# Will this change to a Trainium2 kernel pass its check?

The kernel runs 3 model parts in a row (whispe, codegen350, persimmon) on the 8 cores of one Trainium2 chip. It is written with Tile and Bass and kept as a source tree under src/, which a build step joins into one file. The check builds it, runs it in the instruction-level simulator with the race detector on, and compares the outputs with a reference. The source before the change passes.

## The change

~~~diff
--- a/src/codegen350/finish.py
+++ b/src/codegen350/finish.py
@@ -12,7 +12,7 @@
         nc.tensor.matmul(ps[rows, :], lhsT=kit.consts.pick3[: Y0 + 1, rows], rhs=live.y0[: Y0 + 1, cols], start=True, stop=False)
         for t in range(2):
             fold = kit.consts.fold[:, t * OWN : (t + 1) * OWN]
-            nc.tensor.matmul(ps[rows, :], lhsT=fold, rhs=live.got[j][:, t, cols], start=False, stop=t == 1)
+            live.gate3 = nc.tensor.matmul(ps[rows, :], lhsT=fold, rhs=live.got[j][:, t, cols], start=False, stop=t == 1)
         live.sum.append(ps)
 def keep(kit, j, n):
     rows, cols = slice(j * OWN, (j + 1) * OWN), slice(n * COLS, (n + 1) * COLS)
--- a/src/codegen350/flow.py
+++ b/src/codegen350/flow.py
@@ -10,32 +10,38 @@
 from src.common.planner import SP, Op
 from src.persimmon import enter as enter3
 from src.persimmon.merge import Merge
+from src.whispe import finish as finish1
 WEIGHTS = 25.0
 def run(kit):
     kit.arena.stage("codegen350.run")
-    with Channel(kit, buffers(kit) + enter3.buffers(kit), 3) as channel:
+    with Channel(kit, finish1.buffers(kit) + buffers(kit) + enter3.buffers(kit), 4) as channel:
         planner.emit(ops(kit, channel), {**attend.SHAPE.pools()})
 def ops(kit, channel):
     live = kit.live
     live.hid, live.mix = kit.sb("codegen350.hid"), kit.sb("codegen350.mix")
     turn = Turn(kit)
     out = turn.ops(0)
-    gate = Op(SP, 0.0, lambda: kit.stream.pump(8, gate=live.gate2), out[:1])
+    def behind():
+        kit.stream.pump(4, gate=live.gate2)
+        finish1.send(kit, channel, live.gate2)
+        finish1.store(kit)
+    gate = Op(SP, 0.0, behind, out[:1])
     span = lambda j: (j * BLOCK, BLOCK)
     keys, first = qkv.Turned(kit, attend.SHAPE, qkv.K, 0, TOKENS), qkv.Turned(kit, attend.SHAPE, qkv.Q, *span(FIRST))
     last, values = qkv.Turned(kit, attend.SHAPE, qkv.Q, *span(LAST)), qkv.Values(kit, attend.SHAPE, qkv.V, 0, TOKENS)
-    out += [gate] + keys.ops(0, turn.puts) + first.ops(1, turn.puts) + values.ops(4, turn.puts) + last.ops(6, turn.puts)
+    out += [gate] + keys.ops(0, turn.puts) + first.ops(1, turn.puts) + values.ops(4, turn.puts) + last.ops(20, turn.puts)
     one, zero = attend.block(kit, FIRST), attend.block(kit, LAST)
+    ups = [Up(kit, FIRST), Up(kit, LAST)]
+    downs = [Down(kit, j, channel) for j in (FIRST, LAST)]
+    enter = enter3.Enter(kit, channel)
     out += one.ops(2, [values.last], keys.puts + first.puts)
-    out += zero.ops(8, [values.last], keys.puts + last.puts)
-    ups = [Up(kit, FIRST), Up(kit, LAST)]
-    out += ups[0].ops(9, 0.0, None, one.exps + zero.exps, turn.puts)
-    downs = [Down(kit, j, channel) for j in (FIRST, LAST)]
+    out += ups[0].ops(9, 0.0, None, one.exps, turn.puts)
     out += downs[0].ops(11, 0.0, ups[0].gelus + [one.last])
-    out += ups[1].ops(20, 0.25, ups[0], (), ())
-    enter = enter3.Enter(kit, channel)
     out += enter.ops(12, downs[0].sent)
-    out += downs[1].ops(22, 0.25, ups[1].gelus + [zero.last])
+    out += zero.ops(20, [values.last], keys.puts + last.puts, ups[0].gelus)
+    out += ups[1].ops(24, 0.1, ups[0], zero.exps, ())
+    out += downs[1].ops(26, 0.1, ups[1].gelus + [zero.last])
+    out.append(Op(SP, 0.0, lambda: kit.stream.pump(4, gate=live.gate3), [enter.total]))
     out += Merge(kit).ops(18, WEIGHTS, [enter.sent])
     return out
 
--- a/src/codegen350/up.py
+++ b/src/codegen350/up.py
@@ -1,8 +1,7 @@
 from src.codegen350.config import HIDDEN, HT
 from src.common.dims import ACTF, BLOCK, KT, P
-from src.common.planner import ACT, PE, Op, act, pe
+from src.common.planner import ACT, PE, TABLE, Op, act, pe
 BANKS = (6, 7)
-TABLE = 1.3
 class Up:
     def __init__(self, kit, j):
         self.kit, self.j, self.ps = kit, j, {}
--- a/src/common/heads.py
+++ b/src/common/heads.py
@@ -1,6 +1,6 @@
 from dataclasses import dataclass
 from src.common.dims import ALU, BF16, BLOCK, COLS, HEAD, P
-from src.common.planner import ACT, DVE, NET, PE, Op, act, dve, pe
+from src.common.planner import ACT, DVE, NET, PE, TABLE, Op, act, dve, pe
 from src.common.softmax import EXTRA, divide, exp, max_to_row, row_max
 PITCH = HEAD + 2
 STEPS = BLOCK // P
@@ -106,11 +106,15 @@
         self.turned = self.kit.ps(self.a.name + ".keys", self.a.keys, (P, STEPS, P), dtype=BF16)
         for i in range(STEPS):
             self.kit.nc.tensor.transpose(self.turned[:, i, :], self.rows[:, i, :], self.kit.consts.eye)
-    def ops(self, rank, values=(), queries=()):
+    def ops(self, rank, values=(), queries=(), table=()):
         out, sums = [], []
         self.exps = []
         for h, u in enumerate(self.units):
             mine, ex = u.ops(rank + h, queries)
+            if table and h == 0:
+                ex[0].cost += TABLE
+            for op in ex:
+                op.after += list(table)
             self.exps += ex
             n = sum(self.a.seen(STEPS * self.j + i) // P for i in range(STEPS))
             first = [sums[0]] if h else []
--- a/src/common/planner.py
+++ b/src/common/planner.py
@@ -2,6 +2,7 @@
 from dataclasses import dataclass, field
 PE, ACT, DVE, POOL, SP, NET = "PE", "ACT", "DVE", "POOL", "SP", "NET"
 HOP = 0.08
+TABLE = 1.3
 def pe(*columns):
     return sum(n / 1950 + 0.01 for n in columns)
 def act(n, count=1):
--- a/src/common/softmax.py
+++ b/src/common/softmax.py
@@ -12,7 +12,7 @@
     nc = kit.nc
     nc.vector.reciprocal(rec[:], total)
     nc.vector.tensor_tensor(out, mixed, rec[:].to_broadcast(list(mixed.shape)), ALU.mult)
-def prepare(kit, name, memset, other=None):
+def operands(kit, name, memset):
     live = kit.live
     live.q = [kit.sb(f"{name}.q{h}") for h in range(2)]
     live.k = [kit.sb(f"{name}.k{h}") for h in range(2)]
@@ -20,7 +20,8 @@
     for t in (live.q, live.k):
         memset(t[0][HEAD:P, :], 0.0)
         memset(t[1][0:HEAD, :], 0.0)
+def ones(kit, memset):
     for h, at in enumerate(EXTRA):
-        (other or memset)(live.k[h][at : at + 1, :], 1.0)
-    (other or memset)(live.v[:, :, :, HEAD : HEAD + 1], 1.0)
+        memset(kit.live.k[h][at : at + 1, :], 1.0)
+    memset(kit.live.v[:, :, :, HEAD : HEAD + 1], 1.0)
 
--- a/src/persimmon/enter.py
+++ b/src/persimmon/enter.py
@@ -22,7 +22,7 @@
         self.kit.nc.gpsimd.tensor_copy(y1[LO:HI, WIDTH:IN], y1[LO:HI, :WIDTH])
     def ops(self, rank, got):
         norm, n = self.norm, self.n
-        total = Op(PE, pe(*[COLS] * 6), lambda: finish2.run(self.kit, FIRST), [got], rank)
+        total = self.total = Op(PE, pe(*[COLS] * 6), lambda: finish2.run(self.kit, FIRST), [got], rank)
         stats = Op(DVE, 1.5, lambda: norm.stats([self.part(0), self.part(1)]), [total], rank)
         root = Op(POOL, 0.75, norm.root, [stats], rank)
         centers = [Op(DVE, dve(COLS), lambda: norm.center(n[LO:HI, :COLS], self.part(0)), [root], rank)]
--- a/src/persimmon/flow.py
+++ b/src/persimmon/flow.py
@@ -5,31 +5,35 @@
 from src.common.exchange import Channel
 from src.persimmon import down, enter, finish, up
 from src.persimmon.config import HT, IN
-from src.whispe import finish as finish1
-LAST_WAIT = 10
+LAST_WAIT = 8
+EARLY = 3
+LAG = 2
 def run(kit):
     kit.arena.stage("persimmon.up")
     chunks = IN // COLS
-    outs = finish1.buffers(kit) + finish2.buffers(kit) + finish.buffers(kit)
-    with Channel(kit, outs, 2 * chunks + 2) as channel:
+    outs = finish2.buffers(kit) + finish.buffers(kit)
+    with Channel(kit, outs, 2 * chunks + 1) as channel:
         enter.turn(kit)
         for m in range(HT):
             up.run(kit, m)
-            if m == 0:
-                finish1.send(kit, channel, kit.live.gate3)
-                finish1.store(kit)
-        finish2.run(kit, LAST)
-        for n in range(2):
-            finish2.keep(kit, LAST, n)
-        finish2.send(kit, channel)
-        finish2.store(kit)
+            if m == EARLY:
+                output2(kit, channel)
         kit.arena.stage("persimmon.down")
         for n in range(chunks):
             down.run(kit, n, channel)
-            if n:
-                finish.run(kit, n - 1)
-                finish.store(kit, n - 1, channel)
-        warm.matmuls(kit, 1, LAST_WAIT)
-        finish.run(kit, chunks - 1)
-        finish.store(kit, chunks - 1, channel)
+            if n >= LAG:
+                close(kit, n - LAG, channel)
+        for n in range(chunks - LAG, chunks):
+            if n == chunks - 1:
+                warm.matmuls(kit, 1, LAST_WAIT)
+            close(kit, n, channel)
+def output2(kit, channel):
+    finish2.run(kit, LAST)
+    for n in range(2):
+        finish2.keep(kit, LAST, n)
+    finish2.send(kit, channel)
+    finish2.store(kit)
+def close(kit, n, channel):
+    finish.run(kit, n)
+    finish.store(kit, n, channel)
 
--- a/src/persimmon/up.py
+++ b/src/persimmon/up.py
@@ -6,9 +6,7 @@
         live.hid3 = kit.sb("persimmon.hid")
     ps = kit.ps("persimmon.up", BANKS, (P, BLOCK))
     for k in range(KT):
-        mm = nc.tensor.matmul(ps[:], lhsT=live.w[:, k, m * P : (m + 1) * P], rhs=live.ng[:, k, :], start=k == 0, stop=k == KT - 1)
-        if m == k == 0:
-            live.gate3 = mm
+        nc.tensor.matmul(ps[:], lhsT=live.w[:, k, m * P : (m + 1) * P], rhs=live.ng[:, k, :], start=k == 0, stop=k == KT - 1)
     r = kit.sb("persimmon.r")
     nc.scalar.activation(r[:], ps[:], ACTF.Relu, bias=live.bias[:, m : m + 1])
     nc.vector.tensor_tensor(live.hid3[:, m, :], r[:], r[:], ALU.mult)
--- a/src/schedule.py
+++ b/src/schedule.py
@@ -16,7 +16,7 @@
     *vecs.bufs("vecs2", FIRST, LAST),
     Buf("warm.act", (P, 1), F32, FIRST, LAST),
     Buf("y0", (config.ROWS + 1, WIDTH), BF16, FIRST, LAST),
-    Buf("y0all", (config.ROWS, CORES, WIDTH), BF16, plan3.UP, LAST),
+    Buf("y0all", (config.ROWS, CORES, WIDTH), BF16, plan2.RUN, plan2.RUN),
     Buf("y1", (config2.ROWS + 1, config3.IN), BF16, FIRST, LAST),
     Buf("y1all", (config2.ROWS, CORES, WIDTH), BF16, plan3.UP, LAST),
 ]
--- a/src/whispe/begin.py
+++ b/src/whispe/begin.py
@@ -20,9 +20,8 @@
     out_proj.load(kit)
     kit.stream.pump(AHEAD - 4)
 def run(kit, first, channel):
-    softmax.prepare(kit, "whispe", kit.nc.vector.memset, kit.nc.gpsimd.memset)
+    softmax.operands(kit, "whispe", kit.nc.vector.memset)
     ops = [Op(PE, 0.4, lambda: first.turn(0), ready=5.5, rank=1.5)]
-    ops += [Op(POOL, 1.1, lambda t=t: out_proj.own_rows(kit, t), rank=30, patience=1.0, ready=18.0) for t in range(TILES)]
     queries, keys, values = [], [], []
     for j in range(BLOCKS):
         block = norm_a.Block(kit, j)
@@ -32,5 +31,11 @@
         queries.append(q[1:])
         keys += k[1:]
         values += v
+        roots = block.roots
+    ones = Op(POOL, 1.6, lambda: softmax.ones(kit, kit.nc.gpsimd.memset), list(roots), 25)
+    ops.append(ones)
+    for t in range(TILES):
+        ops.append(Op(POOL, 1.1 if t else 6.0, lambda t=t: out_proj.own_rows(kit, t), [ones], 30))
+    keys.append(ones)
     planner.emit(ops + attend.ops(kit, channel, queries, keys, values), attend.SHAPE.pools())
 
--- a/src/whispe/flow.py
+++ b/src/whispe/flow.py
@@ -23,7 +23,8 @@
     out_proj.keep(kit)
 def mlp(kit):
     kit.arena.stage("whispe.ffn")
-    softmax.prepare(kit, "codegen350", kit.nc.gpsimd.memset)
+    softmax.operands(kit, "codegen350", kit.nc.gpsimd.memset)
+    softmax.ones(kit, kit.nc.gpsimd.memset)
     with Channel(kit, enter2.buffers(kit), 1) as channel:
         ffn.run(kit)
         kit.stream.pump(3)
--- a/src/whispe/norm_a.py
+++ b/src/whispe/norm_a.py
@@ -34,6 +34,7 @@
             out, center = [last], Op(DVE, 0.5, lambda: norm.center(n, x), [], rank)
         root = Op(POOL, 0.75, norm.root, [last], rank)
         center.after = [root]
+        self.root = root
         self.flipped = Op(PE, 0.9, self.flip, [center], rank)
         return out + [root, center, self.flipped]
 class Block:
@@ -54,6 +55,7 @@
     def ops(self, needs):
         out = [op for t in self.tiles for op in t.ops()]
         flips = [t.flipped for t in self.tiles]
+        self.roots = [t.root for t in self.tiles]
         self.puts = [Op(DVE if k // 4 else ACT, dve(BLOCK) if k // 4 else act(BLOCK), lambda k=k: self.put(k), flips + needs, PER * self.j + 1) for k in range(KT)]
         return out + self.puts
 
--- a/src/whispe/out_proj.py
+++ b/src/whispe/out_proj.py
@@ -8,13 +8,14 @@
     live = kit.live
     live.xo, live.hi, live.lo = kit.sb("whispe.xo"), kit.sb("whispe.hi"), kit.sb("whispe.lo")
     live.y0, live.y1 = kit.sb("y0"), kit.sb("y1")
-    live.pid = kit.nc.gpsimd.partition_id()
-    kit.nc.gpsimd.memset(live.y1[0:OWN, WIDTH:], 0.0)
 def load(kit):
     live, sync = kit.live, kit.nc.sync
+    kit.nc.vector.memset(live.y1[0:OWN, WIDTH:], 0.0)
     for tile, at, name in ((live.xo, ROWS, "whispe_b_o"), (live.hi, ROWS, "whispe_b_down"), (live.y0, ROWS, "codegen350_b_down"), (live.y1, 2 * OWN, "persimmon_b_down")):
         kit.stream.fetch(tile, [(tile[at : at + 1, :], kit.ins[name].rearrange("(o c) -> o c", o=1))], sync)
 def own_rows(kit, t):
+    if t == 0:
+        kit.live.pid = kit.nc.gpsimd.partition_id()
     rows = kit.ins["whispe_x"][bass.ds(kit.live.pid * HALF + t * P, HALF), :]
     kit.nc.gpsimd.dma_start(out=kit.live.xo[t * HALF : (t + 1) * HALF, :], in_=rows)
 def residual(kit):
~~~

## Review

No result has been printed yet. This call asks how the old src/codegen350/flow.py ordered gate, enter, Merge and the channel.

~~~text
$ cat -n src/codegen350/flow.py | sed -n '1,40p'
1	from src.codegen350 import attend, qkv
2	from src.codegen350.down import Down, buffers
3	from src.codegen350.config import TOKENS
4	from src.codegen350.enter import Turn
5	from src.codegen350.flow_dims import FIRST, LAST
6	from src.codegen350.up import Up
7	from src.common import planner
8	from src.common.dims import BLOCK
9	from src.common.exchange import Channel
10	from src.common.planner import SP, Op
11	from src.persimmon import enter as enter3
12	from src.persimmon.merge import Merge
13	WEIGHTS = 25.0
14	def run(kit):
15	    kit.arena.stage("codegen350.run")
16	    with Channel(kit, buffers(kit) + enter3.buffers(kit), 3) as channel:
17	        planner.emit(ops(kit, channel), {**attend.SHAPE.pools()})
18	def ops(kit, channel):
19	    live = kit.live
20	    live.hid, live.mix = kit.sb("codegen350.hid"), kit.sb("codegen350.mix")
21	    turn = Turn(kit)
22	    out = turn.ops(0)
23	    gate = Op(SP, 0.0, lambda: kit.stream.pump(8, gate=live.gate2), out[:1])
24	    span = lambda j: (j * BLOCK, BLOCK)
25	    keys, first = qkv.Turned(kit, attend.SHAPE, qkv.K, 0, TOKENS), qkv.Turned(kit, attend.SHAPE, qkv.Q, *span(FIRST))
26	    last, values = qkv.Turned(kit, attend.SHAPE, qkv.Q, *span(LAST)), qkv.Values(kit, attend.SHAPE, qkv.V, 0, TOKENS)
27	    out += [gate] + keys.ops(0, turn.puts) + first.ops(1, turn.puts) + values.ops(4, turn.puts) + last.ops(6, turn.puts)
28	    one, zero = attend.block(kit, FIRST), attend.block(kit, LAST)
29	    out += one.ops(2, [values.last], keys.puts + first.puts)
30	    out += zero.ops(8, [values.last], keys.puts + last.puts)
31	    ups = [Up(kit, FIRST), Up(kit, LAST)]
32	    out += ups[0].ops(9, 0.0, None, one.exps + zero.exps, turn.puts)
33	    downs = [Down(kit, j, channel) for j in (FIRST, LAST)]
34	    out += downs[0].ops(11, 0.0, ups[0].gelus + [one.last])
35	    out += ups[1].ops(20, 0.25, ups[0], (), ())
36	    enter = enter3.Enter(kit, channel)
37	    out += enter.ops(12, downs[0].sent)
38	    out += downs[1].ops(22, 0.25, ups[1].gelus + [zero.last])
39	    out += Merge(kit).ops(18, WEIGHTS, [enter.sent])
40	    return out
~~~

The diff adds costs and after lists to Op objects. This call asks how src/common/planner.py orders the operations of each engine and what it does with after, ready, rank and patience.

~~~text
$ cat -n src/common/planner.py | sed -n '1,56p'
1	from collections import defaultdict
2	from dataclasses import dataclass, field
3	PE, ACT, DVE, POOL, SP, NET = "PE", "ACT", "DVE", "POOL", "SP", "NET"
4	HOP = 0.08
5	def pe(*columns):
6	    return sum(n / 1950 + 0.01 for n in columns)
7	def act(n, count=1):
8	    return count * (0.2 + n * 0.00083)
9	def dve(n, count=1):
10	    return count * (0.08 + n * 0.00104)
11	def net(megabytes):
12	    return 3.5 + 3 * megabytes
13	@dataclass(eq=False)
14	class Op:
15	    engine: str
16	    cost: float
17	    emit: object
18	    after: list = field(default_factory=list)
19	    rank: float = 0.0
20	    patience: float = 0.0
21	    pool: str = None
22	    frees: list = field(default_factory=list)
23	    ready: float = 0.0
24	def order(ops, pools):
25	    end, busy, takes, freed_by = {}, defaultdict(float), defaultdict(list), {}
26	    for op in ops:
27	        for taker in op.frees:
28	            freed_by[taker] = op
29	    left, out = list(ops), []
30	    def start(op):
31	        if any(a not in end for a in op.after):
32	            return None
33	        at = max([busy[op.engine], op.ready] + [end[a] + (HOP if a.engine != op.engine else 0.0) for a in op.after])
34	        if op.pool and len(takes[op.pool]) >= pools[op.pool]:
35	            last = freed_by[takes[op.pool][-pools[op.pool]]]
36	            if last not in end:
37	                return None
38	            at = max(at, end[last] + HOP)
39	        return at
40	    while left:
41	        starts = [(at + op.patience, op.rank, at, i) for i, op in enumerate(left) if (at := start(op)) is not None]
42	        assert starts, "the stage's work waits for itself"
43	        _, _, at, i = min(starts)
44	        op = left.pop(i)
45	        end[op] = busy[op.engine] = at + op.cost
46	        if op.pool:
47	            takes[op.pool].append(op)
48	        out.append((at, op))
49	    out.sort(key=lambda x: x[0])
50	    return out, max(end.values())
51	def emit(ops, pools):
52	    ordered, length = order(ops, pools)
53	    for _, op in ordered:
54	        op.emit()
55	    print("PLAN", len(ops), round(length, 1), [round(at, 1) for at, op in ordered if op.engine == NET])
56	    return length
~~~

src/common/planner.py emits in order of planned start and asserts when nothing can start. Hazards named: after += on shared lists, pool slots held by late exps. This call asks how heads.py builds after lists, pools and frees.

~~~text
$ cat -n src/common/heads.py | sed -n '1,80p'
1	from dataclasses import dataclass
2	from src.common.dims import ALU, BF16, BLOCK, COLS, HEAD, P
3	from src.common.planner import ACT, DVE, NET, PE, Op, act, dve, pe
4	from src.common.softmax import EXTRA, divide, exp, max_to_row, row_max
5	PITCH = HEAD + 2
6	STEPS = BLOCK // P
7	@dataclass(frozen=True)
8	class Shape:
9	    name: str
10	    tokens: int
11	    causal: bool
12	    scale: float
13	    scores: tuple
14	    keys: tuple
15	    mixed: int
16	    row: int
17	    def seen(self, t):
18	        return (t + 1) * P if self.causal else self.tokens
19	    def chunks(self, j):
20	        n = [self.seen(STEPS * j + i) for i in range(STEPS)]
21	        out = [[(i, 0, min(COLS, n[i]))] for i in range(STEPS)]
22	        rest = [(i, COLS, n[i] - COLS) for i in range(STEPS) if n[i] > COLS]
23	        return out + ([rest] if rest else [])
24	    def pools(self):
25	        return {"scores": len(self.scores), "keys": len(self.keys), "row": 1, "mixed": 1}
26	class Unit:
27	    def __init__(self, kit, a, j, h):
28	        self.kit, self.a, self.j, self.h = kit, a, j, h
29	        self.neg, self.ps, self.tiles = kit.sb(a.name + ".neg"), {}, {}
30	        self.chunks = a.chunks(j)
31	        split = len(self.chunks) > STEPS
32	        self.part = [kit.sb(a.name + ".max") for _ in range(2)] if split else [self.neg]
33	        self.pairs = a.seen(STEPS * j + 1) // (2 * P)
34	    def score(self, c):
35	        kit, a, nc, live = self.kit, self.a, self.kit.nc, self.kit.live
36	        ps = self.ps[c] = kit.ps(a.name + ".scores", a.scores, (P, COLS))
37	        for at, (i, first, n) in enumerate(self.chunks[c]):
38	            t = STEPS * self.j + i
39	            out, lhs = ps[:, at * n : (at + 1) * n], live.q[self.h][:, t * P : (t + 1) * P]
40	            nc.tensor.matmul(out, lhsT=lhs, rhs=live.k[self.h][:, first : first + n], start=True, stop=not a.causal, skip_group_check=True)
41	            if a.causal:
42	                nc.tensor.matmul(out[:, n - P :], lhsT=kit.consts.eye, rhs=kit.consts.mask, start=False, stop=True, skip_group_check=True)
43	    def max(self, c):
44	        i, _, n = self.chunks[c][0]
45	        m = len(self.chunks[c])
46	        row_max(self.kit, self.part[c // STEPS][:, i : i + m], self.ps[c][:, : m * n].rearrange("p (m n) -> p m n", m=m))
47	    def combine(self):
48	        self.kit.nc.vector.tensor_tensor(self.neg[:], self.part[0][:], self.part[1][:], ALU.min)
49	    def row(self):
50	        at = EXTRA[self.h]
51	        self.ps["row"] = self.kit.ps(self.a.name + ".row", [self.a.row], (P, BLOCK))
52	        for i in range(STEPS):
53	            max_to_row(self.kit, self.ps["row"][at : at + 1, i * P : (i + 1) * P], self.neg[:, i : i + 1], self.kit.consts.eye)
54	    def copy(self):
55	        at, j = EXTRA[self.h], self.j
56	        self.kit.nc.scalar.copy(self.kit.live.q[self.h][at : at + 1, j * BLOCK : (j + 1) * BLOCK], self.ps["row"][at : at + 1, :])
57	    def keys(self, pair):
58	        kit, a, j, nc, live = self.kit, self.a, self.j, self.kit.nc, self.kit.live
59	        ps = self.ps["keys", pair] = kit.ps(a.name + ".keys", a.keys, (P, 2, BLOCK))
60	        edge = a.causal and pair == j
61	        for i in range(2):
62	            t, c = 2 * pair + i, i * P if edge else 0
63	            rhs = live.q[self.h][:, j * BLOCK + c : (j + 1) * BLOCK]
64	            nc.tensor.matmul(ps[:, i, c:], lhsT=live.k[self.h][:, t * P : (t + 1) * P], rhs=rhs, start=True, stop=not edge, skip_group_check=True)
65	            if edge:
66	                nc.tensor.matmul(ps[:, i, c : c + P], lhsT=kit.consts.mask, rhs=kit.consts.eye, start=False, stop=True, skip_group_check=True)
67	    def exp(self, pair):
68	        kit, a, ps = self.kit, self.a, self.ps["keys", pair]
69	        p = self.tiles[pair] = kit.sb(a.name + ".p")
70	        if a.causal and pair == self.j:
71	            for i in range(2):
72	                exp(kit, p[:, i, i * P :], ps[:, i, i * P :], a.scale)
73	        else:
74	            exp(kit, p[:], ps[:], a.scale)
75	    def sums(self, block):
76	        a, h = self.a, self.h
77	        for i in range(STEPS):
78	            n = a.seen(STEPS * self.j + i) // P
79	            for t in range(n):
80	                lhs, rhs = self.tiles[t // 2][:, t % 2, i * P : (i + 1) * P], self.kit.live.v[:, t, h, : HEAD + 1]
~~~

The rest of src/common/heads.py holds the ops method that the diff changes. This call asks which lists each Unit and Block operation takes, and what the added gelus of the first Up do to them.

~~~text
$ cat -n src/common/heads.py | sed -n '81,125p'
81	                self.kit.nc.tensor.matmul(block.mixed[:, i, h, : HEAD + 1], lhsT=lhs, rhs=rhs, start=t == 0, stop=t == n - 1)
82	    def ops(self, rank, needs):
83	        cols = [sum(n for _, _, n in c) for c in self.chunks]
84	        score = [Op(PE, pe(n), lambda c=c: self.score(c), list(needs), rank, pool="scores") for c, n in enumerate(cols)]
85	        top = [Op(DVE, dve(n), lambda c=c: self.max(c), [score[c]], rank, frees=[score[c]]) for c, n in enumerate(cols)]
86	        if len(self.part) > 1:
87	            top.append(Op(DVE, 0.15, self.combine, list(top), rank))
88	        row = Op(PE, pe(P, P), self.row, list(top), rank, pool="row")
89	        copy = Op(ACT, act(BLOCK), self.copy, [row], rank, frees=[row])
90	        keys = [Op(PE, pe(BLOCK, BLOCK), lambda p=p: self.keys(p), [copy], rank, pool="keys") for p in range(self.pairs)]
91	        ex = [Op(ACT, act(2 * BLOCK), lambda p=p: self.exp(p), [keys[p]], rank, frees=[keys[p]]) for p in range(self.pairs)]
92	        return score + top + [row, copy] + keys + ex, ex
93	class Block:
94	    def __init__(self, kit, a, j, send=None, put=None):
95	        self.kit, self.a, self.j, self.send, self.put = kit, a, j, send, put
96	        self.units = [Unit(kit, a, j, h) for h in range(2)]
97	    def open(self):
98	        self.mixed, self.rows = self.kit.ps(self.a.name + ".mixed", [self.a.mixed], (P, STEPS, 2, PITCH)), self.kit.sb(self.a.name + ".rows")
99	        self.units[0].sums(self)
100	    def divide(self):
101	        groups = lambda ap: ap.rearrange("p i h e -> p (i h) e")
102	        mixed = self.mixed[:]
103	        out = self.rows[:].rearrange("p i (h e) -> p (i h) e", h=2)
104	        divide(self.kit, out, groups(mixed[:, :, :, :HEAD]), groups(mixed[:, :, :, HEAD : HEAD + 1]), self.kit.sb(self.a.name + ".rec"))
105	    def turn(self):
106	        self.turned = self.kit.ps(self.a.name + ".keys", self.a.keys, (P, STEPS, P), dtype=BF16)
107	        for i in range(STEPS):
108	            self.kit.nc.tensor.transpose(self.turned[:, i, :], self.rows[:, i, :], self.kit.consts.eye)
109	    def ops(self, rank, values=(), queries=()):
110	        out, sums = [], []
111	        self.exps = []
112	        for h, u in enumerate(self.units):
113	            mine, ex = u.ops(rank + h, queries)
114	            self.exps += ex
115	            n = sum(self.a.seen(STEPS * self.j + i) // P for i in range(STEPS))
116	            first = [sums[0]] if h else []
117	            sums.append(Op(PE, n * 0.035, (lambda: self.units[1].sums(self)) if h else self.open, ex + list(values) + first, rank + h, pool=None if h else "mixed"))
118	            out += mine + [sums[-1]]
119	        div = Op(DVE, 0.6, self.divide, list(sums), rank + 1, frees=[sums[0]])
120	        if self.send:
121	            self.last = Op(NET, 0.0, lambda: self.send(self.j, self.rows), [div], rank + 1)
122	            return out + [div, self.last]
123	        turn = Op(PE, pe(P, P), self.turn, [div], rank + 1, pool="keys")
124	        self.last = Op(ACT, act(BLOCK), lambda: self.put(self.j, self.turned), [turn], rank + 1, frees=[turn])
125	        return out + [div, turn, self.last]
~~~

src/common/heads.py copies needs per score but holds sums on ex plus values. This call asks which banks src/codegen350/up.py takes, and which after lists order it against row and mixed.

~~~text
$ cat -n src/codegen350/up.py | sed -n '1,29p'
1	from src.codegen350.config import HIDDEN, HT
2	from src.common.dims import ACTF, BLOCK, KT, P
3	from src.common.planner import ACT, PE, Op, act, pe
4	BANKS = (6, 7)
5	TABLE = 1.3
6	class Up:
7	    def __init__(self, kit, j):
8	        self.kit, self.j, self.ps = kit, j, {}
9	    def matmuls(self, m, part):
10	        kit, b = self.kit, m // 2
11	        w = kit.stream.get("codegen350.up").rearrange("p (k c) -> p k c", c=HIDDEN)
12	        if m % 2 == part == 0:
13	            self.ps[b] = kit.ps("codegen350.up", [BANKS[b]], (P, 2, BLOCK))
14	        for k in range(part * KT // 2, (part + 1) * KT // 2):
15	            rhs = kit.live.h[:, k, self.j * BLOCK : (self.j + 1) * BLOCK]
16	            kit.nc.tensor.matmul(self.ps[b][:, m % 2, :], lhsT=w[:, k, m * P : (m + 1) * P], rhs=rhs, start=k == 0, stop=k == KT - 1)
17	    def gelu(self, m):
18	        out, bias = self.kit.live.hid[:, m, self.j, :], self.kit.vecs.col("codegen350_b_up", m)
19	        self.kit.nc.scalar.activation(out, self.ps[m // 2][:, m % 2, :], ACTF.Gelu_apprx_tanh, bias=bias)
20	    def ops(self, rank, patience, before, exps, needs):
21	        out, self.gelus = [], []
22	        for m in range(HT):
23	            for part in range(2):
24	                after = out[-1:] + list(needs) + (before.gelus[m // 2 * 2 : m // 2 * 2 + 2] if before else [])
25	                out.append(Op(PE, pe(*[BLOCK] * (KT // 2)), lambda m=m, part=part: self.matmuls(m, part), after, rank, patience))
26	        for m, mm in enumerate(out[1::2]):
27	            cost = act(BLOCK) + (TABLE if exps and m == 0 else 0.0)
28	            self.gelus.append(Op(ACT, cost, lambda m=m: self.gelu(m), [mm] + list(exps) + self.gelus[-1:], rank + 1))
29	        return out + self.gelus
~~~

The codegen350 flow lines showed Down built with the channel, and the diff makes enter.total a new prerequisite. This call asks which PSUM tiles and sends src/codegen350/down.py makes and in what order they use the channel sems.

~~~text
$ cat -n src/codegen350/down.py | sed -n '1,34p'
1	from src.codegen350.attend import SHAPE
2	from src.codegen350.config import BLOCKS, HT
3	from src.common.dims import COLS, KT, P, WIDTH
4	from src.common.planner import ACT, DVE, NET, PE, Op, act, dve, net, pe
5	def buffers(kit):
6	    kit.live.got = [kit.sb("codegen350.got") for _ in range(BLOCKS)]
7	    return [t[:] for t in kit.live.got]
8	class Down:
9	    def __init__(self, kit, j, channel):
10	        self.kit, self.j, self.channel, self.ps = kit, j, channel, {}
11	        self.part = kit.sb("codegen350.part")
12	    def matmuls(self, t, n):
13	        kit, live = self.kit, self.kit.live
14	        w_o = kit.stream.get("codegen350.qkvo")[:, 3 * KT * P : 4 * KT * P]
15	        down = kit.stream.get("codegen350.down").rearrange("p (k c) -> p k c", c=WIDTH)
16	        rows, cols = slice(t * P, (t + 1) * P), slice(n * COLS, (n + 1) * COLS)
17	        ps = self.ps[t, n] = kit.ps(*(("codegen350.keys", SHAPE.keys) if n else ("codegen350.scores", SHAPE.scores)), (P, COLS))
18	        for m in range(HT):
19	            kit.nc.tensor.matmul(ps[:], lhsT=live.hid[:, m, self.j, rows], rhs=down[:, m, cols], start=m == 0, stop=False)
20	        kit.nc.tensor.matmul(ps[:], lhsT=live.mix[:, self.j, rows], rhs=w_o[:, cols], start=False, stop=True)
21	    def put(self, t, n):
22	        out = self.part[:, t, n * COLS : (n + 1) * COLS]
23	        (self.kit.nc.scalar.copy if n else self.kit.nc.vector.tensor_copy)(out, self.ps[t, n][:])
24	    def send(self):
25	        self.channel.swap(self.kit.live.got[self.j][:], self.part[:], "R (S p) t c -> S (R p) t c")
26	    def ops(self, rank, patience, needs):
27	        out, puts = [], []
28	        for t in range(2):
29	            for n in range(WIDTH // COLS):
30	                mm = Op(PE, pe(*[COLS] * (HT + 1)), lambda t=t, n=n: self.matmuls(t, n), list(needs), rank, patience, "keys" if n else "scores")
31	                puts.append(Op(ACT if n else DVE, act(COLS) if n else dve(COLS), lambda t=t, n=n: self.put(t, n), [mm], rank, frees=[mm]))
32	                out.append(mm)
33	        self.sent = Op(NET, net(1.0), self.send, list(puts), rank)
34	        return out + puts + [self.sent]
~~~

The diff exposes enter.total and hangs the second pump on it, which sets gate3 from finish2.run. This call asks what src/persimmon/enter.py builds after it and which buffers and sends it owns.

~~~text
$ cat -n src/persimmon/enter.py | sed -n '1,44p'
1	from src.codegen350 import finish as finish2
2	from src.codegen350.flow_dims import FIRST
3	from src.common.dims import BF16, BLOCK, COLS, KT, OWN, P, WIDTH
4	from src.common.norms import Norm
5	from src.common.planner import ACT, DVE, NET, PE, POOL, Op, act, dve, net, pe
6	from src.persimmon.config import IN
7	LO, HI = FIRST * OWN, (FIRST + 1) * OWN
8	TURN, HALF = (6, 7), KT // 2
9	def buffers(kit):
10	    kit.live.rows3 = kit.sb("persimmon.rows")
11	    return [kit.live.rows3[:]]
12	class Enter:
13	    def __init__(self, kit, channel):
14	        self.kit, self.channel = kit, channel
15	        self.norm, self.n = Norm(kit, "persimmon.ln", LO, HI), kit.sb("persimmon.n")
16	    def part(self, i):
17	        return self.kit.live.sum[i][LO:HI, :]
18	    def send(self):
19	        self.channel.gather(self.kit.live.rows3[:], self.n[LO:HI, :], "R (t i) c -> S (R i) t c", t=2)
20	    def double(self):
21	        y1 = self.kit.live.y1
22	        self.kit.nc.gpsimd.tensor_copy(y1[LO:HI, WIDTH:IN], y1[LO:HI, :WIDTH])
23	    def ops(self, rank, got):
24	        norm, n = self.norm, self.n
25	        total = Op(PE, pe(*[COLS] * 6), lambda: finish2.run(self.kit, FIRST), [got], rank)
26	        stats = Op(DVE, 1.5, lambda: norm.stats([self.part(0), self.part(1)]), [total], rank)
27	        root = Op(POOL, 0.75, norm.root, [stats], rank)
28	        centers = [Op(DVE, dve(COLS), lambda: norm.center(n[LO:HI, :COLS], self.part(0)), [root], rank)]
29	        centers.append(Op(ACT, act(COLS), lambda: norm.center_act(n[LO:HI, COLS:], self.part(1)), [root], rank))
30	        self.sent = Op(NET, net(0.5), self.send, centers, rank)
31	        keeps = [Op(DVE if i else ACT, dve(COLS) if i else act(COLS), lambda i=i: finish2.keep(self.kit, FIRST, i), centers, rank + 5) for i in range(2)]
32	        return [total, stats, root, *centers, self.sent, *keeps, Op(POOL, 1.1, self.double, keeps, rank + 5)]
33	def turn(kit):
34	    nc, live = kit.nc, kit.live
35	    live.ng = kit.sb("persimmon.h")
36	    for b, bank in enumerate(TURN):
37	        ps = kit.ps("persimmon.turn", [bank], (P, HALF, BLOCK), dtype=BF16)
38	        for k in range(HALF):
39	            for t in range(2):
40	                rows = live.rows3[:, t, (b * HALF + k) * P : (b * HALF + k + 1) * P]
41	                nc.tensor.transpose(ps[:, k, t * P : (t + 1) * P], rows, kit.consts.eye)
42	        for k in range(0, HALF, 2):
43	            copy = nc.scalar.copy if k else nc.vector.tensor_copy
44	            copy(live.ng[:, b * HALF + k : b * HALF + k + 2, :], ps[:, k : k + 2, :])
~~~

Merge is given enter.sent, and the second ring pump, pump(4), now sits behind gate3. This call asks which ring tiles src/persimmon/merge.py reads and where.

~~~text
$ cat -n src/persimmon/merge.py | sed -n '1,35p'
1	from src.common.dims import ACTF, ALU, KT, P
2	from src.common.planner import ACT, DVE, PE, Op, act
3	from src.persimmon.config import HIDDEN, HT, PAIR
4	BANK = 5
5	def tile_of(kit, k):
6	    half, k = divmod(k, KT)
7	    slot = kit.stream.get(f"persimmon.up{k // PAIR}").rearrange("p (k c) -> p k c", c=HIDDEN)
8	    return slot[:, half * PAIR + k % PAIR, :]
9	class Merge:
10	    def __init__(self, kit):
11	        self.kit, self.half = kit, {}
12	        self.w = kit.live.w = kit.sb("persimmon.w")
13	    def scale(self, k):
14	        t = self.half[k] = self.kit.sb("persimmon.half")
15	        self.kit.nc.scalar.activation(t[:], tile_of(self.kit, k), ACTF.Copy, scale=self.kit.vecs.col("persimmon_g_m", k))
16	    def add(self, k):
17	        gain = self.kit.vecs.col("persimmon_g_m", KT + k)
18	        self.kit.nc.vector.scalar_tensor_tensor(self.w[:, k, :], tile_of(self.kit, KT + k), gain, self.half[k][:], ALU.mult, ALU.add)
19	    def products(self, m):
20	        if m == 0:
21	            self.ps = self.kit.ps("persimmon.bias", [BANK], (P, HT))
22	        for k in range(2 * KT):
23	            lhs, rhs = tile_of(self.kit, k)[:, m * P : (m + 1) * P], self.kit.vecs.col16("persimmon_b_m", k)
24	            self.kit.nc.tensor.matmul(self.ps[:, m : m + 1], lhsT=lhs, rhs=rhs, start=k == 0, stop=k == 2 * KT - 1)
25	    def bias(self):
26	        self.kit.live.bias = self.kit.sb("persimmon.bias")
27	        self.kit.nc.vector.tensor_tensor(self.kit.live.bias[:], self.ps[:], self.kit.vecs.span("persimmon_b_up"), ALU.add)
28	    def ops(self, rank, ready, needs):
29	        out, tens = [], []
30	        for k in range(KT):
31	            a = Op(ACT, act(HIDDEN), lambda k=k: self.scale(k), [], rank, 0.3, ready=ready + k)
32	            out += [a, Op(DVE, 1.35, lambda k=k: self.add(k), [a], rank, 0.3)]
33	        for m in range(HT):
34	            tens.append(Op(PE, 0.45, lambda m=m: self.products(m), list(needs) + tens[-1:], rank, 0.3, ready=ready + KT))
35	        return out + tens + [Op(DVE, 0.15, self.bias, list(tens), rank)]
~~~

up.py takes banks 6 and 7 and merge.py bank 5. This call asks which banks codegen350/attend.py names.

~~~text
$ grep -rnE . src/codegen350/attend.py
1:from src.codegen350.config import SCALE, TOKENS
2:from src.common import heads
3:SHAPE = heads.Shape("codegen350", TOKENS, True, SCALE, scores=(0, 1), keys=(2, 3), mixed=4, row=5)
4:def block(kit, j):
5:    def put(j, turned):
6:        kit.nc.scalar.copy(kit.live.mix[:, j, :], turned[:].rearrange("p t q -> p (t q)"))
7:    return heads.Block(kit, SHAPE, j, put=put)
~~~

enter.py builds total from finish2.run and reads live.sum in stats, centers and keeps. This call asks which PSUM banks src/codegen350/finish.py gives to live.sum and how its matmuls set gate3.

~~~text
$ cat -n src/codegen350/finish.py | sed -n '1,28p'
1	from src.codegen350.config import ROWS, TILES
2	from src.common.dims import COLS, CORES, HALF, OWN, P, WIDTH
3	from src.whispe.config import ROWS as Y0
4	BANKS = (4, 5)
5	def run(kit, j):
6	    nc, live = kit.nc, kit.live
7	    rows = slice(j * OWN, (j + 1) * OWN)
8	    live.sum = []
9	    for n in range(WIDTH // COLS):
10	        cols = slice(n * COLS, (n + 1) * COLS)
11	        ps = kit.ps("codegen350.sum", [BANKS[n]], (ROWS, COLS))
12	        nc.tensor.matmul(ps[rows, :], lhsT=kit.consts.pick3[: Y0 + 1, rows], rhs=live.y0[: Y0 + 1, cols], start=True, stop=False)
13	        for t in range(2):
14	            fold = kit.consts.fold[:, t * OWN : (t + 1) * OWN]
15	            nc.tensor.matmul(ps[rows, :], lhsT=fold, rhs=live.got[j][:, t, cols], start=False, stop=t == 1)
16	        live.sum.append(ps)
17	def keep(kit, j, n):
18	    rows, cols = slice(j * OWN, (j + 1) * OWN), slice(n * COLS, (n + 1) * COLS)
19	    (kit.nc.vector.tensor_copy if n else kit.nc.scalar.copy)(kit.live.y1[rows, cols], kit.live.sum[n][rows, :])
20	def buffers(kit):
21	    kit.live.y1all = kit.sb("y1all")
22	    return [kit.live.y1all[:]]
23	def send(kit, channel):
24	    channel.gather(kit.live.y1all[:], kit.live.y1[:ROWS, :WIDTH], "R p c -> S p R c")
25	def store(kit):
26	    for t in range(TILES):
27	        rows = kit.outs[1][t * P : (t + 1) * P, :].rearrange("(r i) c -> i r c", r=CORES)
28	        kit.nc.sync.dma_start(out=rows, in_=kit.live.y1all[t * HALF : (t + 1) * HALF, :, :])
~~~

codegen350 attention takes mixed bank 4 and row bank 5, finish.py sums take banks 4 and 5, and merge bias takes bank 5. The planned start of finish2.run seems to fall between zero's open and divide on bank 4. This call asks how Tile treats an offset allocation over a live tile.

~~~text
$ grep -rnE 'overlap|released before|after release|use.after|stale|deadlock|offset: *(Optional|int)|offset=' docs
(library or docs, not printed)
~~~

Lines 48 to 50 of docs/trainium-docs/programming-models/02-tile.md speak of tiles placed by hand with overlapping offsets. This call asks what Tile does when an overwritten tile is used again later.

~~~text
$ cat -n docs/trainium-docs/programming-models/02-tile.md | sed -n '40,60p'
(library or docs, not printed)
~~~

The Tile page says the first write on shared bytes waits for the last use of earlier tiles, so an interleaved pair on one in-order engine would cycle. Working the planner rules by hand puts finish2.run at 36.06, between zero's open at 34.07 and its second sums, which could start at 36.16 at the earliest. Does the check show the cycle on bank 4?

## Verdict

1. The change ranks zero (the LAST block) at 20, and holds its exps behind ups[0].gelus; enter.total still follows downs[0].sent with rank 12, as before.
2. attend.py line 3 gives mixed bank 4 and row bank 5; codegen350/finish.py line 4 gives live.sum banks 4 and 5. No planner pool covers both, and total waits only for downs[0].sent; before, rank 8 and ups[0]'s wait for zero.exps likely put zero earlier.
3. By hand from planner.py lines 5 to 49: the last put of downs[0] ends at 29.40; 0.08 + 6.5 + 0.08 gives total at 36.06. Merge scales (ready 25 + k) delay zero's exps: the first ends at 33.99, so open takes bank 4 at 34.07; the second ends at 36.08, so its sums could start at 36.16 at the earliest. Total is emitted between them.
4. The Tile page says a first write waits for the last use of earlier tiles there. Total on PE waits for zero's divide on DVE, which needs the second sums, behind total on PE: a cycle, so the check deadlocks. The margin is 0.10.
5. Row on bank 5 is copied by ACT without later PE work: no cycle.
6. Open: the SBUF total with y0all in RUN, the collective's handling of y0all and the store on SP, and the ones operands (softmax.py and norm_a.py unread).

Forecast: deadlock.

## The check

~~~text
tile_stack_whispe_codegen350_persimmon.py: 45 modules, 1515 lines
E   concourse.bass_interp.DeadlockException: Deadlock detected!
E   Tile codegen350_sum_0_1888 (needed by I-1889, InstMatmult from src/codegen350/finish.py:12) is waiting for a slot of tag 'offset=8192 bytes=2048 bufs=1 align_bytes=32' of pool 'banks' (bufs=1); all of that tag's slots are held by codegen350_mixed_1_1872.
E   If the tiles on a line above must be live at the same time, raise bufs= for their tag or give some of them another tag.
E   If tiles on the same bytes must be live at the same time, give one of them other bytes, for example with offset= or a larger ring window.
Core 0 deadlocked waiting for tile slot codegen350_sum_0_1888 (space=PSUM, bytes=262144, tag=Some("offset=8192 bytes=2048 bufs=1 align_bytes=32_banks_98")) in I-1889
(cores stuck: [0]; every core's waits and its program are in check.log)
1 failed
~~~

## Finding the cause

The check did show the cycle on bank 4: codegen350_sum_0 waits for the slot held by codegen350_mixed_1. This call asks which instructions check.log lists around I-1872 and I-1889, so that the emission order of zero's second sums, the divide and the total can be read.

~~~text
$ grep -rnE 'mixed_1|sum_0|I-18[789][0-9]\b|waiting|heads.py:81|PLAN' check.log
6:Core 0, ins I-1890, InstMatmult from src/codegen350/finish.py:15 deadlocked waiting for instruction I-1889, InstMatmult from src/codegen350/finish.py:12 to start in instruction I-1890
7:Core 0, ins I-1891, InstMatmult from src/codegen350/finish.py:15 deadlocked waiting for instruction I-1890, InstMatmult from src/codegen350/finish.py:15 to start in instruction I-1891
8:Core 0, ins I-1893, InstMatmult from src/codegen350/finish.py:12 deadlocked waiting for instruction I-1891, InstMatmult from src/codegen350/finish.py:15 to start in instruction I-1893
9:Core 0, ins I-1894, InstMatmult from src/codegen350/finish.py:15 deadlocked waiting for instruction I-1893, InstMatmult from src/codegen350/finish.py:12 to start in instruction I-1894
10:Core 0, ins I-1895, InstMatmult from src/codegen350/finish.py:15 deadlocked waiting for instruction I-1894, InstMatmult from src/codegen350/finish.py:15 to start in instruction I-1895
11:Core 0, ins I-1897, InstMatmult from src/common/heads.py:81 deadlocked waiting for instruction I-1895, InstMatmult from src/codegen350/finish.py:15 to start in instruction I-1897
12:Core 0, ins I-1898, InstMatmult from src/common/heads.py:81 deadlocked waiting for instruction I-1897, InstMatmult from src/common/heads.py:81 to start in instruction I-1898
13:Core 0, ins I-1899, InstMatmult from src/common/heads.py:81 deadlocked waiting for instruction I-1898, InstMatmult from src/common/heads.py:81 to start in instruction I-1899
14:Core 0, ins I-1899, InstMatmult from src/common/heads.py:81 deadlocked waiting for instruction I-1897, InstMatmult from src/common/heads.py:81 to start in instruction I-1899
15:Core 0, ins I-1902, BassTileCriticalSection from src/common/stream.py:23 deadlocked waiting for instruction I-1895, InstMatmult from src/codegen350/finish.py:15 to complete in instruction I-1902
16:Core 0, ins I-1904, InstRemoteWaitInc from src/common/stream.py:23 deadlocked waiting for instruction I-1902, BassTileCriticalSection from src/common/stream.py:23 to start in instruction I-1904
17:Core 0, ins I-2609, InstNoOp from src/common/stream.py:23 deadlocked waiting for instruction I-1904, InstRemoteWaitInc from src/common/stream.py:23 to start in instruction I-2609
18:Core 0, ins I-2609, InstNoOp from src/common/stream.py:23 deadlocked waiting for instruction I-1902, BassTileCriticalSection from src/common/stream.py:23 to start in instruction I-2609
19:Core 0, ins I-2610, InstRemoteWaitInc from src/common/stream.py:23 deadlocked waiting for instruction I-1904, InstRemoteWaitInc from src/common/stream.py:23 to complete in instruction I-2610
20:Core 0, ins I-2610, InstRemoteWaitInc from src/common/stream.py:23 deadlocked waiting for instruction I-2609, InstNoOp from src/common/stream.py:23 to start in instruction I-2610
21:Core 0, ins I-2612, InstRemoteWaitInc from src/common/stream.py:23 deadlocked waiting for instruction I-2610, InstRemoteWaitInc from src/common/stream.py:23 to start in instruction I-2612
[cut]
~~~

A cure would place enter.total after zero's divide, which needs that operation exposed. This call asks for the lines in src/ that match .total, div, zero with a dot, finish2.run, self.sums or after.append, to choose lines that occur once.

~~~text
$ grep -rnE '\.total\b|\bdiv\b|zero\.|finish2\.run|self\.sums|after\.append' src
src/common/heads.py:123:        div = Op(DVE, 0.6, self.divide, list(sums), rank + 1, frees=[sums[0]])
src/common/heads.py:125:            self.last = Op(NET, 0.0, lambda: self.send(self.j, self.rows), [div], rank + 1)
src/common/heads.py:126:            return out + [div, self.last]
src/common/heads.py:127:        turn = Op(PE, pe(P, P), self.turn, [div], rank + 1, pool="keys")
src/common/heads.py:129:        return out + [div, turn, self.last]
src/whispe/norm_a.py:27:            a = Op(ACT, act(WIDTH), lambda: norm.total(x, n), [], rank, ready=at)
src/persimmon/flow.py:31:    finish2.run(kit, LAST)
src/persimmon/enter.py:25:        total = self.total = Op(PE, pe(*[COLS] * 6), lambda: finish2.run(self.kit, FIRST), [got], rank)
src/codegen350/flow.py:41:    out += zero.ops(20, [values.last], keys.puts + last.puts, ups[0].gelus)
src/codegen350/flow.py:42:    out += ups[1].ops(24, 0.1, ups[0], zero.exps, ())
src/codegen350/flow.py:43:    out += downs[1].ops(26, 0.1, ups[1].gelus + [zero.last])
src/codegen350/flow.py:44:    out.append(Op(SP, 0.0, lambda: kit.stream.pump(4, gate=live.gate3), [enter.total]))
~~~

The result showed the order in check.log: finish.py matmuls I-1889 to I-1895, then heads.py:81 matmuls I-1897 to I-1899, then the divide I-1920 behind norms.py statistics I-1910 to I-1913. Line 123 of heads.py and line 41 of codegen350/flow.py each occur once. Does ordering enter.total after zero's divide clear the cycle and let the check finish?

The message names codegen350_sum_0 (finish.py:12) waiting for bank 4, held by codegen350_mixed_1. attend.py line 3 and finish.py line 4 name that same bank. The planner puts zero's first sums, which open mixed, before enter.total, and its second sums after it: in check.log, heads.py:81 matmuls I-1897 to I-1899 wait behind finish.py matmuls I-1889 to I-1895. Mixed is released only by zero's divide (I-1920, I-1921), which needs those second sums, and which also stands on the vector engine behind the norm statistics I-1910 to I-1913 that need the total. The change set this off by ranking zero at 20 with exps behind ups[0].gelus (zero.ops line), while enter.total still depended on downs[0].sent alone.

~~~diff
--- a/src/codegen350/flow.py
+++ b/src/codegen350/flow.py
@@ -39,6 +39,7 @@
     out += downs[0].ops(11, 0.0, ups[0].gelus + [one.last])
     out += enter.ops(12, downs[0].sent)
     out += zero.ops(20, [values.last], keys.puts + last.puts, ups[0].gelus)
+    enter.total.after.append(zero.div)
     out += ups[1].ops(24, 0.1, ups[0], zero.exps, ())
     out += downs[1].ops(26, 0.1, ups[1].gelus + [zero.last])
     out.append(Op(SP, 0.0, lambda: kit.stream.pump(4, gate=live.gate3), [enter.total]))
--- a/src/common/heads.py
+++ b/src/common/heads.py
@@ -120,7 +120,7 @@
             first = [sums[0]] if h else []
             sums.append(Op(PE, n * 0.035, (lambda: self.units[1].sums(self)) if h else self.open, ex + list(values) + first, rank + h, pool=None if h else "mixed"))
             out += mine + [sums[-1]]
-        div = Op(DVE, 0.6, self.divide, list(sums), rank + 1, frees=[sums[0]])
+        div = self.div = Op(DVE, 0.6, self.divide, list(sums), rank + 1, frees=[sums[0]])
         if self.send:
             self.last = Op(NET, 0.0, lambda: self.send(self.j, self.rows), [div], rank + 1)
             return out + [div, self.last]
~~~

The build gets past the wait on bank 4, since both sums and the divide of zero are emitted before finish2.run on the tensor and vector engines. The check likely passes; the parts still unread, such as the operand memsets and the y0all exchange, are the remaining doubt.

~~~text
tile_stack_whispe_codegen350_persimmon.py: 45 modules, 1516 lines
Relative error of output 0 in the simulator: 3.338e-03
Relative error of output 1 in the simulator: 4.806e-03
Relative error of output 2 in the simulator: 5.592e-03
1 passed
~~~

The fix was run again with one part left out at a time (lines of the changed kernel):
- src/codegen350/flow.py:42: needed; without it: E   concourse.bass_interp.DeadlockException: Deadlock detected!
- src/common/heads.py:123: needed; without it: E   AttributeError: 'common_heads__Block' object has no attribute 'div'

## Why

The changed kernel fails at the build, in Tile's scheduler. The mixed tile (src/codegen350/attend.py) and the first sum tile (src/codegen350/finish.py) both take bank 4. The check shows codegen350_sum_0 waiting for the slot held by codegen350_mixed_1, while heads.py:81 matmuls I-1897 to I-1899, zero's second sums, stand behind the finish.py matmuls up to I-1895. The divide that reads mixed needs both of zero's sums, so the wait is circular. With zero.div appended to enter.total.after the check passed; without that line it ended in a deadlock. The runs do not isolate which part of the change moved the total between the sums.

In these runs, the total on the shared bank failed when emitted between zero's two sums and held once ordered after zero's divide, while the source before the change passed without that added dependency.

Read before the verdict: src/codegen350/flow.py:1-40, src/common/planner.py:1-56, src/common/heads.py:1-80, src/common/heads.py:81-125, src/codegen350/up.py:1-29, src/codegen350/down.py:1-34, src/persimmon/enter.py:1-44, src/persimmon/merge.py:1-35, src/codegen350/finish.py:1-28, docs/trainium-docs/programming-models/02-tile.md:40-60.
